# Will this change to a Trainium2 kernel pass its check?

The kernel runs 3 model parts in a row (unet, rnnt, qwen05) on the 8 cores of one Trainium2 chip. It is written with Tile and Bass and kept as a source tree under src/, which a build step joins into one file. The check builds it, runs it in the instruction-level simulator with the race detector on, and compares the outputs with a reference. The source before the change passes.

## The change

~~~diff
--- a/src/qwen05/layer.py
+++ b/src/qwen05/layer.py
@@ -13,9 +13,8 @@
         att.project(k, p, a, w)
         if i:
             ffn.fold(k, p, b)
-            att.heads(k, p, a, b, 2 * i)
-        else:
-            att.heads(k, p, a)
+            norm.norm(k, p, b, 2 * i)
+        att.heads(k, p, a)
         norm.turn(k, b)
         att.project(k, p, b, w)
         att.out(k, a, w)
--- a/src/unet/load.py
+++ b/src/unet/load.py
@@ -4,7 +4,7 @@
 TILES = "(p k) c -> p k c"
 def first(k, p):
     ins = k.group("unet_")
-    loads = [whole(p.xs, ins["x"][:, :].rearrange("(p n) c -> p n c", n=6))]
+    loads = [whole(p.xs, ins["x"][:, :].rearrange("(n p) c -> p n c", n=6))]
     for i, n in enumerate(cf.GAINS):
         loads.append(Load(p.rows, p.rows[i : i + 1, :], ins[n][0:1, :] if n == "time" else ins[n][:].unsqueeze(0)))
     return loads + [whole(p.w1, ins["w_c1"][:, :, :].rearrange("j (p k) c -> p j k c", k=cf.KT))]
--- a/src/unet/norms.py
+++ b/src/unet/norms.py
@@ -18,17 +18,15 @@
     return order.section(k, pe=[*small, *turned], dve=[*small, *source], pool=[p.w, k.c.neg_half], act=[p.w, *source])
 def first(k, p):
     pair = k.arena.pairs[0]
-    ps, out = pair[0:80, 0, :].bitcast(BF16), p.h[:].rearrange("c (p n) -> c n p", n=6)
-    parts = [ps[:, b * cf.HALF : (b + 1) * cf.HALF] for b in range(2)]
+    ps = pair[0:80, 0, :].bitcast(BF16)[:, 0 : cf.T]
     with open_section(k, p, [pair, p.pend], [p.rows, k.c.ident]) as s:
-        groupnorm.stats(k, s, parts, p)
+        groupnorm.stats(k, s, halves(ps), p)
         s.dve.wait(s.dve, columns.to_columns(k, s, p.cols[:], p.rows[:], 7))
         s.dve.up(k.nc.vector.tensor_add(p.pend[:], p.col["b_c1c"], p.col["time"]))
-        wide = [part.rearrange("c (n p) -> c n p", n=3) for part in parts]
-        groupnorm.run(k, s, wide, [out[:, 3 * b : 3 * b + 3, :] for b in range(2)], p, p.col["g_r1"], p.col["b_r1"], ACTF.Silu, 7)
+        groupnorm.run(k, s, halves(ps), halves(p.h), p, p.col["g_r1"], p.col["b_r1"], ACTF.Silu, 7)
     send(k, p, 0)
     with order.section(k, dve=[pair, p.x]) as s:
-        s.dve.up(k.nc.vector.tensor_copy(p.x[:].rearrange("c (p n) -> c n p", n=6), ps[:, 0 : cf.T].rearrange("c (n p) -> c n p", n=6)))
+        s.dve.up(k.nc.vector.tensor_copy(p.x[:], ps))
 def second(k, p, pair):
     with open_section(k, p, [pair, p.pend]) as s:
         groupnorm.stats(k, s, banks(pair), p)
~~~

## Review

No result has been printed yet. The change alters src/qwen05/layer.py, src/unet/load.py and src/unet/norms.py. Which files make up the source tree, so that the definitions these three files use can be located?

~~~text
$ wc -l src/*
    1 src/NAME
  206 src/build.py
   29 src/common/arena.py
   65 src/common/attend.py
    6 src/common/columns.py
   27 src/common/consts.py
   19 src/common/exchange.py
   30 src/common/groupnorm.py
   18 src/common/kernel.py
   31 src/common/order.py
   29 src/common/stream.py
    6 src/main.py
   74 src/qwen05/attention.py
   11 src/qwen05/config.py
   50 src/qwen05/ffn.py
   50 src/qwen05/layer.py
   29 src/qwen05/load.py
   35 src/qwen05/norm.py
   50 src/qwen05/plan.py
   37 src/qwen05/tables.py
   12 src/rnnt/config.py
   31 src/rnnt/drive.py
   15 src/rnnt/layer.py
   19 src/rnnt/load.py
   45 src/rnnt/lstm.py
   68 src/rnnt/mlp.py
   35 src/rnnt/plan.py
   60 src/schedule.py
   18 src/shards.py
   48 src/unet/attention.py
    9 src/unet/config.py
   14 src/unet/conv.py
    8 src/unet/enter.py
   21 src/unet/layer.py
   30 src/unet/leave.py
   18 src/unet/load.py
   49 src/unet/norms.py
   35 src/unet/plan.py
 1338 total
~~~

The listing gave the files; src/qwen05/layer.py has 50 lines and is the first one changed. In which order do its sections stand, and which arguments do att.heads and norm.norm take there?

~~~text
$ cat -n src/qwen05/layer.py | sed -n '1,50p'
1	from src.qwen05 import attention as att
2	from src.qwen05 import ffn
3	from src.qwen05 import norm
4	FIRST, LAST = slice(0, 3), slice(3, 5)
5	def run(k, p, weights, during):
6	    a, b = p.halves
7	    norm.norm(k, p, a, 0)
8	    norm.norm(k, p, b, 0)
9	    for i, w in enumerate(weights):
10	        if i == 0:
11	            norm.turn(k, a)
12	            during(i, "turned")
13	        att.project(k, p, a, w)
14	        if i:
15	            ffn.fold(k, p, b)
16	            att.heads(k, p, a, b, 2 * i)
17	        else:
18	            att.heads(k, p, a)
19	        norm.turn(k, b)
20	        att.project(k, p, b, w)
21	        att.out(k, a, w)
22	        att.heads(k, p, b, a, 2 * i + 1)
23	        k.table("Silu")
24	        norm.turn(k, a)
25	        ffn.up(k, p, a, w, FIRST)
26	        during(i, "up")
27	        att.out(k, b, w)
28	        norm.norm(k, p, b, 2 * i + 1)
29	        ffn.up(k, p, a, w, LAST)
30	        during(i, "later")
31	        for t in range(2):
32	            ffn.down(k, a, w, t)
33	        norm.turn(k, b)
34	        ffn.up(k, p, b, w, FIRST)
35	        during(i, "last")
36	        ffn.fold(k, p, a)
37	        if i == 0:
38	            norm.norm(k, p, a, 2)
39	        else:
40	            ffn.finish(k, p, a)
41	        ffn.up(k, p, b, w, LAST)
42	        k.table("Exp")
43	        ffn.down(k, b, w, 0)
44	        if i == 0:
45	            norm.turn(k, a)
46	        ffn.down(k, b, w, 1)
47	    ffn.fold(k, p, b)
48	    ffn.finish(k, p, b)
49	    for h in (a, b):
50	        ffn.store(k, p, h)
~~~

Those lines show att.heads called with b and 2*i only for i above 0 at line 16, and norm.turn(k, b) following at line 19. What does heads do with the two optional arguments, and where in its stream does it place the norm?

~~~text
$ cat -n src/qwen05/attention.py | sed -n '1,74p'
1	from concourse import mybir
2	from src.common import attend
3	from src.common import order
4	from src.common.arena import BF16
5	from src.qwen05 import config as cf
6	from src.qwen05 import norm
7	ALU, ACTF = mybir.AluOpType, mybir.ActivationFunctionType
8	def project(k, p, h, w):
9	    nc, v, pairs, at = k.nc, k.nc.vector, k.arena.pairs, slice(h.g * cf.HALF, (h.g + 1) * cf.HALF)
10	    qk, swapped, rows = pairs[3], pairs[0], pairs[1]
11	    rope = [*h.raw, *h.t1, *h.t2, h.q, h.k, p.cos, p.sin]
12	    pe = [w.q, w.k, w.v, h.ht, p.perm, *h.raw, qk, swapped, rows]
13	    with order.section(k, pe=pe, act=[qk, *h.raw, p.cols], dve=[swapped, rows, p.bv, h.v, *rope]) as s:
14	        for j, wt in enumerate((w.q, w.k)):
15	            for t in range(cf.KT):
16	                mm = nc.tensor.matmul(qk[:, j, 0 : cf.HALF], lhsT=wt[:, t, :], rhs=h.ht[:, t, :], start=t == 0, stop=t == cf.KT - 1)
17	            s.act.wait(s.pe, s.pe.up(mm))
18	            bias = p.cols[:, 2 * w.layer + j : 2 * w.layer + j + 1]
19	            raw = s.act.up(nc.scalar.activation(out=h.raw[j][:], in_=qk[:, j, 0 : cf.HALF], func=ACTF.Identity, scale=1.0 if j else 0.125, bias=bias))
20	            s.dve.wait(s.act, raw)
21	            s.dve.up(v.tensor_mul(h.t1[j][:], h.raw[j][:], p.cos[:, at]))
22	        for r in range(2):
23	            for t in range(cf.KT):
24	                mm = nc.tensor.matmul(rows[:, 0, r * 128 : r * 128 + 128], lhsT=h.ht[:, t, r * 128 : r * 128 + 128], rhs=w.v[:, t, :], start=t == 0, stop=t == cf.KT - 1)
25	            s.pe.wait(s.act, r + 1)
26	            turn = nc.tensor.matmul(swapped[:, r, 0 : cf.HALF], lhsT=p.perm[:], rhs=h.raw[r][:], start=True, stop=True)
27	            s.dve.wait(s.pe, s.pe.up(turn))
28	            s.dve.wait(s.dve, s.dve.up(v.tensor_mul(h.t2[r][:], swapped[:, r, 0 : cf.HALF], p.sin[:, at])))
29	            s.dve.up(v.tensor_add((h.k if r else h.q)[:], h.t1[r][:], h.t2[r][:]))
30	        s.dve.up(v.tensor_tensor(
31	            out=h.v[:], in0=rows[:, 0, 0 : cf.HALF].rearrange("p (r c) -> p r c", r=2), in1=p.bv[:, w.layer : w.layer + 1, :].broadcast_to([128, 2, 128]), op=ALU.add))
32	def items(p, h):
33	    out = []
34	    for n in range(4):
35	        j, t = n % 2, h.tiles[1 - n // 2]
36	        rows, own = slice(j * 64, j * 64 + 64), 128 * (t % 2 + 1)
37	        keys = [(0, cf.HALF * f.g, f.k[rows, :]) for f in p.halves[: h.g]] + [(0, cf.HALF * h.g, h.k[rows, 0:own])]
38	        values = [p.halves[r // 2].v[:, r % 2, rows] for r in range(t + 1)]
39	        out.append(attend.Item(q=h.q[rows, t % 2 * 128 : t % 2 * 128 + 128], keys=keys, shape=(1, 128 * (t + 1)), masked=True, values=values, out=h.mix[t % 2][:, rows]))
40	    return out
41	def heads(k, p, h, other=None, gain=None):
42	    pairs, counts = k.arena.pairs, {}
43	    act, dve, pool = norm.tensors(k, p, other) if other else ([], [], [])
44	    def beside(s, step):
45	        if other and step == 0:
46	            counts["act"] = norm.square(k, s, other)
47	        elif other and step == 1:
48	            counts["pool"] = norm.root(k, s, other, counts["act"])
49	        elif other and step == 2:
50	            norm.scale(k, s, p, other, gain, counts["pool"])
51	    known = [x for f in p.halves[: h.g + 1] for x in (f.k, f.v)]
52	    pe = [h.q, *known, p.mask, k.c.ident, *p.p, *p.pt, *pairs]
53	    act, dve = [*pairs[:3], h.soft, *p.p, *p.pt, *act], [*pairs, h.soft, *p.pt, *dve]
54	    with order.section(k, pe=pe, act=act, dve=dve, **({"pool": pool} if other else {})) as s:
55	        done = attend.run(k, s, items(p, h), p.p, p.pt, h.soft, p.mask[:], beside)
56	        for t in range(2):
57	            s.finished(s.dve, done[3 - 2 * t], h.mix[t])
58	    if other:
59	        norm.send(k, other)
60	    k.x.move([(h.mixes[16 * t : 16 * t + 16, :, :], h.mix[t][:]) for t in (1, 0)], rearrange="R (S s) d -> S s R d")
61	def out(k, h, w):
62	    nc, turned, pair = k.nc, k.arena.pairs[2], k.arena.pairs[1]
63	    with order.section(k, pe=[h.mixes, h.mixt, w.o, k.c.ident, turned, pair], dve=[turned, pair, h.mixt, h.x]) as s:
64	        ps, n = turned[:, 0, :].bitcast(BF16), cf.ROWS
65	        for r in range(cf.HEADS):
66	            mm = nc.tensor.transpose(ps[:, r * n : r * n + n], h.mixes[:, r, :], k.c.ident[0:n, 0:n])
67	        s.dve.wait(s.pe, s.pe.up(mm))
68	        s.pe.wait(s.dve, s.dve.up(nc.vector.tensor_copy(h.mixt[:].rearrange("p r t -> p (r t)"), ps[:, 0 : n * cf.HEADS])))
69	        for b in range(2):
70	            cols = slice(b * cf.WIDE, (b + 1) * cf.WIDE)
71	            for r in range(cf.HEADS):
72	                mm = nc.tensor.matmul(pair[0:n, b, 0 : cf.WIDE], lhsT=h.mixt[:, r, :], rhs=w.o[:, r, cols], start=r == 0, stop=r == cf.HEADS - 1)
73	            s.dve.wait(s.pe, s.pe.up(mm))
74	            s.dve.up(nc.vector.tensor_add(h.x[:, cols], pair[0:n, b, 0 : cf.WIDE], h.x[:, cols]))
~~~

In src/qwen05/layer.py norm.norm takes k, p, a half and an index. What does norm.norm do in src/qwen05/norm.py, and is it a plain function or a generator that heads consumes?

~~~text
$ cat -n src/qwen05/norm.py | sed -n '1,35p'
1	from concourse import mybir
2	from src.common import order
3	from src.common.arena import BF16
4	from src.qwen05 import config as cf
5	ALU, ACTF = mybir.AluOpType, mybir.ActivationFunctionType
6	def square(k, s, h):
7	    s.act.up(k.nc.scalar.activation(out=h.sq[:], in_=h.x[:], func=ACTF.Square, accum_out=h.norm[:, 0:1]))
8	    return s.act.n
9	def root(k, s, h, squared):
10	    n = h.norm[:]
11	    s.dve.wait(s.act, squared)
12	    s.pool.wait(s.dve, s.dve.up(k.nc.vector.tensor_scalar(out=n[:, 1:2], in0=n[:, 0:1], scalar1=1.0 / cf.C, scalar2=cf.EPS, op0=ALU.mult, op1=ALU.add)))
13	    return s.pool.up(k.nc.gpsimd.tensor_tensor(out=n[:, 2:3], in0=n[:, 1:2], in1=k.c.neg_half[0 : cf.ROWS, :], op=ALU.pow))
14	def scale(k, s, p, h, gain, rooted):
15	    s.dve.wait(s.pool, rooted)
16	    n = s.dve.up(k.nc.vector.scalar_tensor_tensor(out=h.h[:], in0=h.x[:], scalar=h.norm[:, 2:3], in1=p.gains[:, gain, :], op0=ALU.mult, op1=ALU.mult))
17	    s.finished(s.dve, n, h.h)
18	def tensors(k, p, h):
19	    return [h.x, h.sq, h.norm], [h.x, h.norm, p.gains], [h.norm, k.c.neg_half]
20	def send(k, h):
21	    k.x.gather(h.hrows[:], h.h[:].rearrange_multi_partition("(i s) c -> i s c", i=2), "R i s c -> S (R s) i c")
22	def norm(k, p, h, gain):
23	    act, dve, pool = tensors(k, p, h)
24	    with order.section(k, act=act, dve=dve, pool=pool) as s:
25	        scale(k, s, p, h, gain, root(k, s, h, square(k, s, h)))
26	    send(k, h)
27	def turn(k, h):
28	    nc, pair = k.nc, k.arena.pairs[0]
29	    with order.section(k, pe=[h.hrows, k.c.ident, pair], act=[h.ht, pair], dve=[h.ht, pair]) as s:
30	        for i, (line, copy) in enumerate(((s.act, nc.scalar.copy), (s.dve, nc.vector.tensor_copy))):
31	            ps = pair[:, i, :].bitcast(BF16)
32	            for t in range(cf.KT):
33	                mm = nc.tensor.transpose(ps[:, t * 128 : t * 128 + 128], h.hrows[:, i, t * 128 : t * 128 + 128], k.c.ident[:])
34	            line.wait(s.pe, s.pe.up(mm))
35	            line.up(copy(h.ht[:, :, i * 128 : i * 128 + 128], ps[:, 0 : cf.C].rearrange("p (k t) -> p k t", t=128)))
~~~

The diff gave src/unet/load.py and src/unet/norms.py as the other changed files. What does src/unet/norms.py hold around first, and which readers of p.x and p.h does it name?

~~~text
$ cat -n src/unet/norms.py | sed -n '1,49p'
1	from concourse import mybir
2	from src.common import columns
3	from src.common import groupnorm
4	from src.common import order
5	from src.common.arena import BF16
6	from src.unet import config as cf
7	ALU, ACTF = mybir.AluOpType, mybir.ActivationFunctionType
8	PATTERN = "R p k t -> S (R p) k t"
9	def halves(t):
10	    return [t[:, 0 : cf.HALF], t[:, cf.HALF : cf.T]]
11	def banks(pair):
12	    return [pair[0:80, b, 0 : cf.HALF] for b in range(2)]
13	def send(k, p, turn):
14	    k.x.gather(p.every[turn % 2][:], p.h[:].rearrange_multi_partition("(p k) t -> p k t", k=cf.KT), PATTERN)
15	def open_section(k, p, source, turned=()):
16	    last = k.arena.pairs[3]
17	    small = [*p.norm, last, k.c.groups, k.c.zero_eps]
18	    return order.section(k, pe=[*small, *turned], dve=[*small, *source], pool=[p.w, k.c.neg_half], act=[p.w, *source])
19	def first(k, p):
20	    pair = k.arena.pairs[0]
21	    ps, out = pair[0:80, 0, :].bitcast(BF16), p.h[:].rearrange("c (p n) -> c n p", n=6)
22	    parts = [ps[:, b * cf.HALF : (b + 1) * cf.HALF] for b in range(2)]
23	    with open_section(k, p, [pair, p.pend], [p.rows, k.c.ident]) as s:
24	        groupnorm.stats(k, s, parts, p)
25	        s.dve.wait(s.dve, columns.to_columns(k, s, p.cols[:], p.rows[:], 7))
26	        s.dve.up(k.nc.vector.tensor_add(p.pend[:], p.col["b_c1c"], p.col["time"]))
27	        wide = [part.rearrange("c (n p) -> c n p", n=3) for part in parts]
28	        groupnorm.run(k, s, wide, [out[:, 3 * b : 3 * b + 3, :] for b in range(2)], p, p.col["g_r1"], p.col["b_r1"], ACTF.Silu, 7)
29	    send(k, p, 0)
30	    with order.section(k, dve=[pair, p.x]) as s:
31	        s.dve.up(k.nc.vector.tensor_copy(p.x[:].rearrange("c (p n) -> c n p", n=6), ps[:, 0 : cf.T].rearrange("c (n p) -> c n p", n=6)))
32	def second(k, p, pair):
33	    with open_section(k, p, [pair, p.pend]) as s:
34	        groupnorm.stats(k, s, banks(pair), p)
35	        groupnorm.run(k, s, banks(pair), halves(p.h), p, p.col["g_r2"], p.col["b_r2"], ACTF.Silu, 7, pending=p.pend[:])
36	    send(k, p, 1)
37	def third(k, p, pair):
38	    with open_section(k, p, [p.x, pair, p.res]) as s:
39	        for part, conv in zip(halves(p.x), banks(pair)):
40	            n = s.dve.up(k.nc.vector.scalar_tensor_tensor(out=part, in0=conv, scalar=p.col["b_c2c"], in1=part, op0=ALU.add, op1=ALU.add))
41	        s.dve.wait(s.dve, n)
42	        groupnorm.stats(k, s, halves(p.x), p)
43	        groupnorm.run(k, s, halves(p.x), halves(p.h), p, p.col["g_at"], p.col["b_at"], ACTF.Identity, 7)
44	        s.act.up(k.nc.scalar.activation(
45	            out=p.res[:].rearrange("c r (n s) -> c n r s", s=16), in_=p.x[:].rearrange("c (n r s) -> c n r s", n=6, s=16),
46	            func=ACTF.Identity, bias=p.col["b_o"], scale=1.0))
47	    send(k, p, 2)
48	    k.x.scatter(p.resid_d[:, :], p.res[:], "R c S t -> S (R c) t")
49	    k.nc.sync.dma_start(out=p.resid[:], in_=p.resid_d[:, :].rearrange("(k p) t -> p k t", p=128))
~~~

heads interleaves square, root and scale of the other half through beside and calls send at line 59 after its section; norm.norm puts the three in one section, then send. In norms.py first reordered n and p. How does src/unet/load.py load p.xs?

~~~text
$ cat -n src/unet/load.py | sed -n '1,18p'
1	from concourse import bass
2	from src.common.stream import Load, whole
3	from src.unet import config as cf
4	TILES = "(p k) c -> p k c"
5	def first(k, p):
6	    ins = k.group("unet_")
7	    loads = [whole(p.xs, ins["x"][:, :].rearrange("(p n) c -> p n c", n=6))]
8	    for i, n in enumerate(cf.GAINS):
9	        loads.append(Load(p.rows, p.rows[i : i + 1, :], ins[n][0:1, :] if n == "time" else ins[n][:].unsqueeze(0)))
10	    return loads + [whole(p.w1, ins["w_c1"][:, :, :].rearrange("j (p k) c -> p j k c", k=cf.KT))]
11	def second(k, p):
12	    ins, pair = k.group("unet_"), (k.pid % 5) * cf.PAIR
13	    loads = [whole(p.w2, ins["w_c2"][:, :, :].rearrange("j (p k) c -> p j k c", k=cf.KT))]
14	    loads += [Load(p.qrows, p.qrows[i : i + 1, :], ins["b_" + n][bass.ds(pair, cf.PAIR)].unsqueeze(0)) for i, n in enumerate("qk")]
15	    loads.append(whole(p.bv, ins["b_v"][bass.ds(pair, cf.PAIR)].partition_broadcast(128)))
16	    for w, n in ((p.wq, "w_q"), (p.wk, "w_k"), (p.wv, "w_v")):
17	        loads.append(whole(w, ins[n][:, :].rearrange(TILES, k=cf.KT)[:, :, bass.ds(pair, cf.PAIR)]))
18	    return loads + [whole(p.wo, ins["w_o"][:, :].rearrange("(r p) c -> p r c", p=128))]
~~~

src/unet/norms.py first reads the bank of pairs[0] that an earlier stage fills. Hazards to settle are the token order of p.h and p.x after the load change, and the loads' form. How does src/unet/enter.py write that bank from p.xs?

~~~text
$ cat -n src/unet/enter.py | sed -n '1,8p'
1	from src.common import order
2	from src.common.arena import BF16
3	def run(k, p):
4	    pair = k.arena.pairs[0]
5	    with order.section(k, pe=[p.xs, k.c.ident, pair]) as s:
6	        for n in range(6):
7	            mm = k.nc.tensor.transpose(pair[0:80, 0, :].bitcast(BF16)[:, n * 128 : n * 128 + 128], p.xs[:, n, :], k.c.ident[:])
8	        s.pe.up(mm)
~~~

The enter lines transpose xs[:, n, :] to columns n*128 on, so (n p) on the load yields natural order in ps; old code undid (p n). The halves of ps now go to groupnorm in place of parts and wide. The width of ps depends on T, and the split into halves on HALF, in the unet configuration, which the listing gave at 9 lines. What are T, HALF and KT?

~~~text
$ cat -n src/unet/config.py | sed -n '1,9p'
1	T = 768
2	C = 640
3	OWN = 80
4	KT = 5
5	HALF = 384
6	HEAD = 64
7	PAIR = 128
8	MINE = 96
9	GAINS = ("g_r1", "b_r1", "b_c1c", "time", "g_r2", "b_r2", "b_c2c", "g_at", "b_at", "b_o")
~~~

heads and norm.norm both open order.section, and norm.norm at the new place opens one more. What does a section in src/common/order.py put on the engines at its start and end, and what does finished do?

~~~text
$ cat -n src/common/order.py | sed -n '1,31p'
1	from contextlib import contextmanager
2	class Line:
3	    def __init__(self, tc, engine, name):
4	        self.engine, self.sem, self.n = engine, tc.alloc_semaphore(name), 0
5	    def up(self, inst):
6	        inst.then_inc(self.sem, 1)
7	        self.n += 1
8	        return self.n
9	    def wait(self, other, n):
10	        if n > 0:
11	            self.engine.wait_ge(other.sem, n)
12	    def own(self):
13	        self.wait(self, self.n)
14	class Lines:
15	    def __init__(self, tc):
16	        nc = tc.nc
17	        self.pe, self.act, self.dve = Line(tc, nc.tensor, "pe"), Line(tc, nc.scalar, "act"), Line(tc, nc.vector, "dve")
18	        self.pool = Line(tc, nc.gpsimd, "pool")
19	        self.early = []
20	    def finished(self, line, n, *tensors):
21	        self.early.append((line, n, tensors))
22	@contextmanager
23	def section(k, **uses):
24	    done, lines = {}, k.lines
25	    lines.early = []
26	    for name in uses:
27	        getattr(lines, name).n = 0
28	    with k.tc.tile_critical(done=done):
29	        yield lines
30	        for line, n, tensors in [(getattr(lines, e), getattr(lines, e).n, t) for e, t in uses.items()] + lines.early:
31	            done.setdefault((line.sem, n), []).extend(t[:] for t in tensors)
~~~

The change moves the send of the b half before heads of a; the gather precedes the move of a's mixes in the exchange, as it did before. How do gather and move in src/common/exchange.py use queues and buffers?

~~~text
$ cat -n src/common/exchange.py | sed -n '1,19p'
1	from contextlib import contextmanager
2	GROUPS = [list(range(8))]
3	class Exchange:
4	    def __init__(self, k):
5	        self.k, self.used = k, 0
6	    @contextmanager
7	    def open(self, outs, sems):
8	        with self.k.tc.collective(replica_groups=GROUPS, shared_outs=[t[:] for t in outs], sems=sems) as self.cc:
9	            yield
10	        assert self.used == sems, self.used
11	    def gather(self, out, in_, pattern, hold=False):
12	        self.move([(out, in_)], hold, repeat=pattern)
13	    def scatter(self, out, in_, pattern):
14	        self.move([(out, in_)], rearrange=pattern)
15	    def move(self, moves, hold=False, **pattern):
16	        sem = self.cc.sems[self.used]
17	        self.used += 1
18	        count = sum(self.cc.remote_dma_broadcast_einops(dst, src, remote_sem=sem, **pattern) for dst, src in moves)
19	        self.cc.wait_inc(sem, count, acquire=[dst for dst, _ in moves], block_collective=hold)
~~~

In heads the gather of b at line 59 already stood ahead of the move of mixes at line 60, so the two keep their sequence. The fold of b at line 15 of src/qwen05/layer.py now stands directly before norm.norm of b. Which engine writes h.x in ffn.fold in src/qwen05/ffn.py, and what orders it with later readers?

~~~text
$ cat -n src/qwen05/ffn.py | sed -n '1,50p'
1	from concourse import mybir
2	from src.common import order
3	from src.qwen05 import config as cf
4	ALU, ACTF = mybir.AluOpType, mybir.ActivationFunctionType
5	def up(k, p, h, w, tiles):
6	    nc, hts = k.nc, cf.HT[tiles]
7	    pairs = [k.arena.pairs[(tiles.start + m) % 4] for m in range(len(hts))]
8	    with order.section(k, pe=[w.gate, w.up, h.ht, *pairs], act=[*pairs, *p.sg], dve=[*pairs, *p.sg, h.hid]) as s:
9	        for m, (lo, n) in enumerate(hts):
10	            ps, sg, at = pairs[m], p.sg[m % 2], tiles.start + m
11	            for b, wt in enumerate((w.gate, w.up)):
12	                for t in range(cf.KT):
13	                    mm = nc.tensor.matmul(ps[0:n, b, 0 : cf.HALF], lhsT=wt[:, t, lo : lo + n], rhs=h.ht[:, t, :], start=t == 0, stop=t == cf.KT - 1)
14	                    if m == b == t == 0:
15	                        k.stream.open(mm)
16	                s.pe.up(mm)
17	            s.act.wait(s.dve, m - 1)
18	            s.act.wait(s.pe, 2 * m + 1)
19	            s.act.up(nc.scalar.activation(out=sg[0:n, :], in_=ps[0:n, 0, 0 : cf.HALF], func=ACTF.Silu))
20	            s.dve.wait(s.pe, 2 * m + 2)
21	            s.dve.wait(s.act, m + 1)
22	            s.dve.up(nc.vector.tensor_mul(h.hid[0:n, at, :], sg[0:n, :], ps[0:n, 1, 0 : cf.HALF]))
23	def down(k, h, w, i):
24	    nc, ps = k.nc, k.arena.pairs[2 + i]
25	    with order.section(k, pe=[h.hid, w.down, ps], act=[ps, h.part[i]], dve=[ps, h.part[i]]) as s:
26	        for b, (line, copy) in enumerate(((s.act, nc.scalar.copy), (s.dve, nc.vector.tensor_copy))):
27	            cols = slice(b * cf.WIDE, (b + 1) * cf.WIDE)
28	            for m, (_, n) in enumerate(cf.HT):
29	                mm = nc.tensor.matmul(ps[:, b, 0 : cf.WIDE], lhsT=h.hid[0:n, m, i * 128 : i * 128 + 128], rhs=w.down[0:n, m, cols], start=m == 0, stop=m == 4)
30	            line.wait(s.pe, s.pe.up(mm))
31	            line.up(copy(h.part[i][:, cols], ps[:, b, 0 : cf.WIDE]))
32	    k.x.scatter(h.parts[i][:], h.part[i][:], "R (S s) c -> S (R s) c")
33	def fold(k, p, h):
34	    nc, ps = k.nc, k.arena.pairs[1]
35	    with order.section(k, pe=[p.fold, *h.parts, ps], dve=[ps, h.x]) as s:
36	        for i in range(2):
37	            for b in range(2):
38	                cols = slice(b * cf.WIDE, (b + 1) * cf.WIDE)
39	                mm = nc.tensor.matmul(ps[0 : cf.ROWS, b, 0 : cf.WIDE], lhsT=p.fold[:, i, :], rhs=h.parts[i][:, cols], start=i == 0, stop=i == 1)
40	                if i:
41	                    s.dve.wait(s.pe, s.pe.up(mm))
42	                    s.dve.up(nc.vector.tensor_add(h.x[:, cols], ps[0 : cf.ROWS, b, 0 : cf.WIDE], h.x[:, cols]))
43	def finish(k, p, h):
44	    with order.section(k, dve=[h.x, h.h]) as s:
45	        s.dve.up(k.nc.vector.tensor_copy(h.h[:], h.x[:]))
46	    k.x.gather(p.slots[h.g][:], h.h[:], "R t c -> S t R c")
47	def store(k, p, h):
48	    rows = k.outs[2][:, :].rearrange("(n c s) f -> n s c f", c=8, s=16)
49	    for i, t in enumerate(h.tiles):
50	        k.nc.sync.dma_start(out=rows[t], in_=p.slots[h.g][i * 16 : i * 16 + 16, :, :])
~~~

Open hazards: the finer-grained load, and the remote overwrite of hrows. The load of wo, with (r p) where TILES has (p k), already gives each partition rows that lie 128 apart. Which readers and writers of p.xs, p.x, hrows and table exist over src?

~~~text
$ grep -rnE '\.xs\b|p\.x\b|u\.x\b|hrows|every\[|\.table\(|def table|def group\b' src
src/qwen05/norm.py:21:    k.x.gather(h.hrows[:], h.h[:].rearrange_multi_partition("(i s) c -> i s c", i=2), "R i s c -> S (R s) i c")
src/qwen05/norm.py:29:    with order.section(k, pe=[h.hrows, k.c.ident, pair], act=[h.ht, pair], dve=[h.ht, pair]) as s:
src/qwen05/norm.py:33:                mm = nc.tensor.transpose(ps[:, t * 128 : t * 128 + 128], h.hrows[:, i, t * 128 : t * 128 + 128], k.c.ident[:])
src/qwen05/layer.py:23:        k.table("Silu")
src/qwen05/layer.py:42:        k.table("Exp")
src/qwen05/plan.py:18:        self.hrows, self.ht = first(name("hrows"), [128, 2, cf.C], BF16), put(name("ht"), [128, 7, cf.HALF], BF16)
src/schedule.py:28:    outs += [t for h in q.halves for t in (h.hrows, h.mixes, *h.parts)]
src/schedule.py:39:        k.table("Silu")
src/schedule.py:42:        k.table("Sigmoid")
src/schedule.py:44:        k.table("Exp")
src/common/kernel.py:15:    def table(self, func):
src/common/kernel.py:17:    def group(self, prefix):
src/unet/layer.py:10:    conv.run(k, p.w1, p.every[0], pairs[0])
src/unet/layer.py:13:    conv.run(k, p.w2, p.every[1], pairs[1])
src/unet/layer.py:17:    k.table("Exp")
src/unet/plan.py:12:        self.xs = put("u_xs", [128, 6, 80], BF16)
src/unet/enter.py:5:    with order.section(k, pe=[p.xs, k.c.ident, pair]) as s:
src/unet/enter.py:7:            mm = k.nc.tensor.transpose(pair[0:80, 0, :].bitcast(BF16)[:, n * 128 : n * 128 + 128], p.xs[:, n, :], k.c.ident[:])
src/unet/attention.py:8:    nc, pairs, every = k.nc, k.arena.pairs, p.every[0]
src/unet/attention.py:16:                    mm = nc.tensor.matmul(pair[:, b, 0 : cf.HALF], lhsT=w[:, t, :], rhs=every[:, t, b * cf.HALF : (b + 1) * cf.HALF], start=t == 0, stop=t == cf.KT - 1)
src/unet/attention.py:27:                    mm = nc.tensor.matmul(pairs[2][:, b, r * 128 : r * 128 + 128], lhsT=every[:, t, at : at + 128], rhs=p.wv[:, t, :], start=t == 0, stop=t == cf.KT - 1)
src/unet/load.py:7:    loads = [whole(p.xs, ins["x"][:, :].rearrange("(p n) c -> p n c", n=6))]
src/unet/norms.py:14:    k.x.gather(p.every[turn % 2][:], p.h[:].rearrange_multi_partition("(p k) t -> p k t", k=cf.KT), PATTERN)
src/unet/norms.py:30:    with order.section(k, dve=[pair, p.x]) as s:
src/unet/norms.py:31:        s.dve.up(k.nc.vector.tensor_copy(p.x[:].rearrange("c (p n) -> c n p", n=6), ps[:, 0 : cf.T].rearrange("c (n p) -> c n p", n=6)))
src/unet/norms.py:38:    with open_section(k, p, [p.x, pair, p.res]) as s:
src/unet/norms.py:39:        for part, conv in zip(halves(p.x), banks(pair)):
src/unet/norms.py:42:        groupnorm.stats(k, s, halves(p.x), p)
src/unet/norms.py:43:        groupnorm.run(k, s, halves(p.x), halves(p.h), p, p.col["g_at"], p.col["b_at"], ACTF.Identity, 7)
src/unet/norms.py:45:            out=p.res[:].rearrange("c r (n s) -> c n r s", s=16), in_=p.x[:].rearrange("c (n r s) -> c n r s", n=6, s=16),
~~~

The rule on non-contiguous DMA was not read, so that point stays open with small weight. Does the changed kernel pass?

## Verdict

1. The change loads unet x as (n p), drops the reordering in norms.first, and runs the norm of b ahead of heads(a) in layer 1.
2. Values: enter.py line 7 puts xs[:, n, :] in columns n*128 on. Formerly xs[p, n] was token 6p+n and first restored it; now it is token 128n+p, already the column. p.h and p.x keep natural order. enter.py holds the one reader of xs; the halves of 384 equal the former parts.
3. Load: the rule on strided DMA was not read, so refusal stays open; load.py line 18 has a like pattern, last axis contiguous.
4. Local order: fold lists h.x under dve, norm lists h.x, h.norm and gains in its section, and send follows on h.h. Fold, norm, up already stand so at layer.py lines 36 to 41. Counts start at 0 per section; heads without other takes its layer 0 form.
5. Exchange: pow, gather of b, then mixes of a remain in that sequence, so slots match.
6. Remote overwrite of hrows of b, the heaviest risk: scale needs fold(b), which needs parts from the peers, sent after down(b), hence after up(b) and turn(b) at line 33, its last reader. This chain holds as before. No hazard likely fires.

Forecast: passes.

## The check

~~~text
tile_stack_unet_rnnt_qwen05.py: 36 modules, 1166 lines
Relative error of output 0 in the simulator: 2.677e-03
Relative error of output 1 in the simulator: 3.638e-03
Relative error of output 2 in the simulator: 4.127e-03
1 passed
~~~

## What the pass rests on

The kernel passed, with errors of 2.677e-03, 3.638e-03 and 4.127e-03; the run did not show what the safety rests on. The fold of b directly before the norm of b is the new adjacency, guarded by h.x in the done list of fold. Where in the library is the done argument of tile_critical described?

~~~text
$ grep -rnE 'done=|`done`|done: ' lib/concourse/tile.py
(nothing)
~~~

That search of tile.py printed no line, so the place was not shown. Which lines of the stub tile_rust.pyi name done and say what happens to a tensor that is not listed?

~~~text
$ grep -rnE '\bdone\b' lib/concourse/tile_rust.pyi
(library or docs, not printed)
~~~

The search pointed to lib/concourse/tile_rust.pyi lines 673 and 854. What do the lines from 849 on say of a tensor that a critical section writes but that done does not list?

~~~text
$ cat -n lib/concourse/tile_rust.pyi | sed -n '845,920p'
(library or docs, not printed)
~~~

Those stub lines give the signature of tile_critical and do not state what an unlisted tensor loses, so that rule stays open. In layer.py fold(b) stands ahead of the norm that the change moved. Does exchanging these two calls bring wrong values, or also a remote overwrite of hrows that the race detector names?

In layer 1 ffn.fold adds the arrived MLP parts to h.x of b, and the moved norm.norm reads that h.x. The order fold before norm is now set by two adjacent lines of src/qwen05/layer.py. With the norm first, Tile still orders the reads and the later adds on h.x, so no race is likely there; hrows of b is likely still guarded by project(a), which needs the peers' norm of a. The normalised rows lack the MLP output of layer 0, so output 2 should fail the comparison.

~~~diff
--- a/src/qwen05/layer.py
+++ b/src/qwen05/layer.py
@@ -12,8 +12,8 @@
             during(i, "turned")
         att.project(k, p, a, w)
         if i:
+            norm.norm(k, p, b, 2 * i)
             ffn.fold(k, p, b)
-            norm.norm(k, p, b, 2 * i)
         att.heads(k, p, a)
         norm.turn(k, b)
         att.project(k, p, b, w)
~~~

Wrong values are likely: the kernel should build and run without a race or deadlock, outputs 0 and 1 should keep 2.677e-03 and 3.638e-03, and output 2 should exceed the tolerance.

~~~text
tile_stack_unet_rnnt_qwen05.py: 36 modules, 1166 lines
Relative error of output 0 in the simulator: 2.677e-03
Relative error of output 1 in the simulator: 3.638e-03
Relative error of output 2 in the simulator: 3.042e-02
E   AssertionError: relative error 3.041617e-02 > 2e-2 in output 2
E   assert 0.030416169844121658 < 0.02
1 failed
~~~

## Why

In src/qwen05/layer.py the changed layer 1 calls ffn.fold on b, which adds the parts of layer 0's MLP to h.x, and then norm.norm, whose square and scale read h.x. The source before the change also folded first, with the norm inside att.heads. With the two calls exchanged the kernel built and ran, but output 2 failed at 3.042e-02 against 2e-2, while outputs 0 and 1 kept their errors. In src/unet, the (n p) load makes the transposes in enter.py write columns in token order, so norms.first fills p.x and p.h without reordering. The passing run fits this, but no run isolates the load, the section waits or the overwrite of hrows. In these runs, layer 1 passed with b's fold ahead of its norm and failed on output 2 with the norm ahead.

Read before the verdict: src/qwen05/layer.py:1-50, src/qwen05/attention.py:1-74, src/qwen05/norm.py:1-35, src/unet/norms.py:1-49, src/unet/load.py:1-18, src/unet/enter.py:1-8, src/unet/config.py:1-9, src/common/order.py:1-31, src/common/exchange.py:1-19, src/qwen05/ffn.py:1-50.
